# Will this change to a Trainium2 kernel pass its check?

The kernel runs 3 model parts in a row (gemma1b, dsv2, olmo1) on the 8 cores of one Trainium2 chip. It is written with Tile and Bass and kept as a source tree under src/, which a build step joins into one file. The check builds it, runs it in the instruction-level simulator with the race detector on, and compares the outputs with a reference. The source before the change passes.

## The change

~~~diff
--- a/src/schedule.py
+++ b/src/schedule.py
@@ -125,10 +125,14 @@
         g_ffn.lower_piece(env, g, 0, 9)
         r.scatter(4, g.partb[:])
         d_attn_out.run(env, d)
+        env.stream.gate()
+        env.stream.batch(*o_layer.loads(env, o)["k"][:2])
         d_ffn.prepare_lower(env, d)
         r.gather(2, d.h0[:])
         r.gather(3, d.h1[:])
         g_fold.run(env, g, second=True)
+        o_cache.run(env, o, 0)
+        o_cache.run(env, o, 1)
         env.nc.scalar.preload_act_table_set(SILU)
 def dsv2_ffn(env, d, o):
     d_ffn.pack(env, d)
@@ -136,7 +140,7 @@
     d_ffn.lift(env, d)
     env.stream.gate()
     env.stream.batch(*d_layer.lower_loads(env, d))
-    env.stream.batch(*o_layer.loads(env, o)["k"][:3])
+    env.stream.batch(o_layer.loads(env, o)["k"][2])
     d_ffn.lift_piece(env, d, 0, 2)
     d_ffn.lower(env, d)
 def tail(env, g, d, o, outs):
@@ -161,11 +165,12 @@
         r.to_rank0(6, g.nat[:48, :], g_output.place(y0))
         on_rank0(tc, lambda: nc.sync.dma_start(outs[0][:, :], y0[:, :]))
         nc.scalar.preload_act_table_set(SILU)
-        for tile in range(3, 6):
-            o_cache.run(env, o, tile - 3)
-            d_ffn.lift_piece(env, d, tile, tile + 1)
+        d_ffn.lift_piece(env, d, 3, 4)
+        o_cache.run(env, o, 2)
+        d_ffn.lift_piece(env, d, 4, 5)
+        o_cache.run(env, o, 3)
+        d_ffn.lift_piece(env, d, 5, 6)
         nc.scalar.preload_act_table_set(LOG_EXP)
-        o_cache.run(env, o, 3)
         o_token.run(env, o)
         o_output.residual(env, o)
         d_ffn.lower_piece(env, d, 0, 8)
~~~

## Review

The change moves two K cache loads and two o_cache.run calls to an earlier phase of src/schedule.py. In which order do the phases in src/schedule.py run?

~~~text
$ cat -n src/schedule.py | sed -n '1,80p'
1	import src.dsv2.attn_out as d_attn_out
2	import src.dsv2.entry as d_entry
3	import src.dsv2.ffn as d_ffn
4	import src.dsv2.fold as d_fold
5	import src.dsv2.keys as d_keys
6	import src.dsv2.latent as d_latent
7	import src.dsv2.layer as d_layer
8	import src.dsv2.mix as d_mix
9	import src.dsv2.output as d_output
10	import src.dsv2.plan as d_plan
11	import src.dsv2.queries as d_queries
12	import src.dsv2.scores as d_scores
13	import src.gemma1b.attn_out as g_attn_out
14	import src.gemma1b.entry as g_entry
15	import src.gemma1b.ffn as g_ffn
16	import src.gemma1b.fold as g_fold
17	import src.gemma1b.keys as g_keys
18	import src.gemma1b.layer as g_layer
19	import src.gemma1b.mix as g_mix
20	import src.gemma1b.output as g_output
21	import src.gemma1b.plan as g_plan
22	import src.gemma1b.queries as g_queries
23	import src.gemma1b.scores as g_scores
24	import src.olmo1.cache as o_cache
25	import src.olmo1.entry as o_entry
26	import src.olmo1.layer as o_layer
27	import src.olmo1.mix as o_mix
28	import src.olmo1.output as o_output
29	import src.olmo1.plan as o_plan
30	import src.olmo1.scores as o_scores
31	import src.olmo1.token as o_token
32	from src.common import setup
33	from src.common.consts import GELU, LOG_EXP, SILU
34	from src.common.env import Env
35	from src.common.exchange import Round, on_rank0
36	def run(tc, ins, outs, stack):
37	    nc = tc.nc
38	    env = Env(tc, ins, stack)
39	    g = env.arena.lay("gemma", g_plan.TABLE)
40	    d = env.arena.lay("dsv2", d_plan.TABLE)
41	    o = env.arena.lay("olmo", o_plan.TABLE)
42	    t = setup.place(nc, env.arena)
43	    with tc.manual_schedule():
44	        gemma_attention(env, g, d, t)
45	        gemma_ffn(env, g, d)
46	        dsv2_attention(env, d, g, o)
47	        dsv2_out(env, d, g, o)
48	        dsv2_ffn(env, d, o)
49	        tail(env, g, d, o, outs)
50	def gemma_attention(env, g, d, t):
51	    nc, tc, stream = env.nc, env.tc, env.stream
52	    nc.sync.dma_start(env.c.ident32[:], t.tables[:, 0:128])
53	    setup.load_first(nc, env.ins, env.c, t)
54	    pid = nc.sync.partition_id()
55	    g_entry.load(nc, env.ins, g, pid)
56	    setup.load_own(nc, env.ins, env.c, t, pid)
57	    *first, wo = g_layer.attention_loads(env, g)
58	    stream.run(first)
59	    with Round(tc, [g.hq[:], g.kvall[:], g.ysums0[:], g.ysums1[:], g.hall0[:], g.hall1[:]]) as r:
60	        g_entry.root(env, g)
61	        g_entry.run(env, g, t)
62	        r.scatter(0, g.hmine[:])
63	        setup.fill_first(nc, env.lanes, env.arena, env.c, t)
64	        g_keys.run(env, g)
65	        r.gather(1, g.kvo[:])
66	        setup.mask(nc, env.lanes, env.c, t)
67	        g_entry.residual(env, g)
68	        g_queries.run(env, g)
69	        stream.gate()
70	        stream.batch(*wo)
71	        lifts = g_layer.lift_loads(env, g)
72	        stream.run([load] for load in lifts[:2])
73	        setup.load_rest(nc, env.ins, env.c, t)
74	        g_scores.run(env, g)
75	        g_mix.run(env, g)
76	        r.scatter(2, g.yhead0[:])
77	        r.scatter(3, g.yhead1[:])
78	        g_attn_out.run(env, g)
79	        stream.gate()
80	        stream.batch(lifts[2])
~~~

Lines 1 to 80 showed the phase order gemma_attention, gemma_ffn, dsv2_attention, dsv2_out, dsv2_ffn, tail, and tiles placed by arena.lay from plan tables. What do lines 80 to 159 of src/schedule.py issue around the moved loads?

~~~text
$ cat -n src/schedule.py | sed -n '80,159p'
80	        stream.batch(lifts[2])
81	        r.gather(4, g.h20[:])
82	        r.gather(5, g.h21[:])
83	        setup.fill_rest(nc, env.lanes, env.arena, env.c, t)
84	def gemma_ffn(env, g, d):
85	    stream = env.stream
86	    stream.gate(ahead=True)
87	    stream.run(g_layer.lower_loads(env, g))
88	    more = d_layer.attention_loads(env, d)
89	    stream.batch(more["w_kv"])
90	    stream.batch(more["w_q"])
91	    d_ffn.prepare(env, d)
92	    g_ffn.first(env, g)
93	def dsv2_attention(env, d, g, o):
94	    nc, tc, stream = env.nc, env.tc, env.stream
95	    lifts = d_layer.lift_loads(env, d)
96	    with Round(tc, [g.sumsa0[:], g.sumsa1[:], d.hall0[:], d.hall1[:], d.latall[:]]) as r:
97	        r.scatter(0, g.parta0[:])
98	        r.scatter(1, g.parta1[:])
99	        d_layer.pack(env, d)
100	        g_ffn.lift_piece(env, g, 0, 4)
101	        nc.scalar.preload_act_table_set(LOG_EXP)
102	        g_fold.run(env, g, second=False)
103	        stream.gate()
104	        more = d_layer.attention_loads(env, d)
105	        stream.batch(more["w_lift"], *more["w_o"])
106	        d_entry.run(env, d)
107	        r.gather(2, d.h0[:])
108	        r.gather(3, d.h1[:])
109	        d_latent.run(env, d)
110	        r.gather(4, d.lat[:])
111	        nc.scalar.preload_act_table_set(GELU)
112	        g_ffn.lift_piece(env, g, 4, 7)
113	        d_keys.pack(env, d)
114	        d_queries.run(env, d)
115	        stream.gate()
116	        stream.batch(*lifts)
117	        d_keys.run(env, d)
118	    nc.scalar.preload_act_table_set(LOG_EXP)
119	    d_scores.run(env, d)
120	    d_mix.run(env, d)
121	def dsv2_out(env, d, g, o):
122	    with Round(env.tc, [d.sums0[:], d.sums1[:], d.hall20[:], d.hall21[:], g.sumsb[:]]) as r:
123	        r.scatter(0, d.part0[:])
124	        r.scatter(1, d.part1[:])
125	        g_ffn.lower_piece(env, g, 0, 9)
126	        r.scatter(4, g.partb[:])
127	        d_attn_out.run(env, d)
128	        d_ffn.prepare_lower(env, d)
129	        r.gather(2, d.h0[:])
130	        r.gather(3, d.h1[:])
131	        g_fold.run(env, g, second=True)
132	        env.nc.scalar.preload_act_table_set(SILU)
133	def dsv2_ffn(env, d, o):
134	    d_ffn.pack(env, d)
135	    d_ffn.pack_more(env, d)
136	    d_ffn.lift(env, d)
137	    env.stream.gate()
138	    env.stream.batch(*d_layer.lower_loads(env, d))
139	    env.stream.batch(*o_layer.loads(env, o)["k"][:3])
140	    d_ffn.lift_piece(env, d, 0, 2)
141	    d_ffn.lower(env, d)
142	def tail(env, g, d, o, outs):
143	    nc, tc, stream = env.nc, env.tc, env.stream
144	    y0, y1, y2 = g_output.buffer(env), d_output.buffers(env), o_output.buffer(env)
145	    into = [d.sumsa[:], o.hall[:], o.mixall[:], d.sumsb0[:], d.sumsb1[:], o.res[:], y0[:], y1[0][:], y1[1][:], y2[:]]
146	    with Round(tc, into) as r:
147	        r.scatter(0, d.parta[:])
148	        d_ffn.lift_piece(env, d, 2, 3)
149	        nc.scalar.preload_act_table_set(LOG_EXP)
150	        g_output.rows(env, g)
151	        d_fold.first(env, d)
152	        stream.gate()
153	        more = o_layer.loads(env, o)
154	        stream.batch(more["k"][3])
155	        stream.batch(*more["qkv"])
156	        stream.batch(*more["v"])
157	        stream.batch(*more["wo"])
158	        o_entry.run(env, o, d.y1t)
159	        r.gather(1, o.h[:])
~~~

Lines 1 to 80 of src/schedule.py showed that tiles of the three models come from one arena with the tables g_plan, d_plan and o_plan. What offsets does the olmo1 plan give its tiles, the K cache tiles among them?

~~~text
$ cat -n src/olmo1/plan.py | sed -n '1,80p'
1	from src.common.arena import BF16, F32, WEIGHT as W, WORK as A
2	TABLE = {
3	    **{f"k{i}": (W + 71232 + 6144 * i, [128, 24, 128], BF16) for i in range(4)},
4	    "v": (W + 46656, [128, 96, 128], BF16),
5	    "wq": (W + 95808, [128, 16, 256], BF16),
6	    "wk": (W + 104000, [128, 16, 256], BF16),
7	    "wv": (W + 138496, [128, 16, 256], BF16),
8	    "wo0": (W + 112192, [128, 8, 256], BF16),
9	    "wo1": (W + 146688, [128, 8, 256], BF16),
10	    "mean": (A + 11520, [128, 6], F32),
11	    "cen": (A + 11552, [128, 16, 6], F32),
12	    "cg": (A + 11936, [128, 16, 6], F32),
13	    "sq": (A + 12320, [128, 16, 6], BF16),
14	    "rs": (A + 12512, [128, 8], F32),
15	    "h": (A + 12544, [128, 16, 6], BF16),
16	    "hall": (A + 13280, [128, 8, 16, 6], BF16),
17	    "qk": (A + 14816, [128, 192], BF16),
18	    "turned": (A + 15200, [128, 192], F32),
19	    "qr": (A + 15968, [128, 192], BF16),
20	    "vt": (A + 16352, [128, 96], F32),
21	    "prod": (A + 16736, [128, 96], F32),
22	    "s": (A + 17120, [128, 96], F32),
23	    "st": (A + 17504, [128, 16], F32),
24	    "p": (A + 17568, [128, 128], BF16),
25	    "inv": (A + 17824, [128, 96], F32),
26	    "pt": (A + 18336, [128, 96], BF16),
27	    "new": (A + 18528, [128, 128], F32),
28	    "t": (A + 19040, [128, 96], F32),
29	    "mix": (A + 19424, [128, 2, 48], BF16),
30	    "mixall": (A + 52256, [128, 8, 2, 48], BF16),
31	    "res": (A + 30400, [128, 8, 2, 6], BF16),
32	    "resp": (A + 30592, [128, 2, 48], BF16),
33	    "x": (A + 30784, [128, 256], BF16),
34	    "y": (A + 31296, [128, 256], BF16),
35	}
~~~

Lines 24 and 25 of src/schedule.py showed that o_cache is src/olmo1/cache.py. Which tiles, PSUM banks and engines does its run function use?

~~~text
$ cat -n src/olmo1/cache.py | sed -n '1,80p'
1	from src.common.arena import half
2	from src.olmo1.config import CHUNK
3	def run(env, m, chunk, banks=(0, 1, 2)):
4	    nc, c, b = env.nc, env.c, [env.banks[i] for i in banks]
5	    keys = (m.k0, m.k1, m.k2, m.k3)[chunk]
6	    with env.lanes.section("olmo.cache", [keys, c.ident, *b]) as s:
7	        pe, act, dve = s.pe, s.act, s.dve
8	        freed = []
9	        for g, at in enumerate(range(0, CHUNK, 8)):
10	            bank = half(b[g % len(b)])
11	            if g >= len(b):
12	                line, count = freed[g - len(b)]
13	                nc.tensor.wait_ge(line.sem, count)
14	            for i in range(8):
15	                end = nc.tensor.transpose(bank[:, 128 * i : 128 * i + 128], keys[:, at + i, :], c.ident[:, :])
16	            full = pe.up(end)
17	            dst = keys[:, at : at + 8, :].rearrange("p n e -> p (n e)")
18	            if (g + chunk) % 2:
19	                nc.vector.wait_ge(pe.sem, full)
20	                freed.append((dve, dve.up(nc.vector.tensor_copy(dst, bank))))
21	            else:
22	                nc.scalar.wait_ge(pe.sem, full)
23	                freed.append((act, act.up(nc.scalar.copy(dst, bank))))
~~~

The olmo1 plan puts k0 at W + 71232 and k1 at W + 77376, each 24 * 128 * 2 = 6144 bytes, and cache.py lines 3 to 23 use env.banks 0, 1 and 2 with ident. Which dsv2 tiles overlap W + 71232 to W + 83520?

~~~text
$ cat -n src/dsv2/plan.py | sed -n '1,80p'
1	from src.common.arena import BF16, F32, WEIGHT as W, WORK as A
2	TABLE = {
3	    "wkv": (W + 69312, [128, 16, 576], BF16),
4	    "wq": (W + 87744, [128, 16, 384], BF16),
5	    "wqr": (W + 100032, [128, 16, 128], BF16),
6	    "lift": (W + 104128, [128, 4, 512], BF16),
7	    "wo": (W + 108224, [128, 2, 2048], BF16),
8	    "gate": (W + 116416, [128, 11040], BF16),
9	    "up": (W, [128, 11040], BF16),
10	    "down": (W + 22080, [128, 6, 2048], BF16),
11	    "wkr": (A + 25152, [128, 16, 128], BF16),
12	    "hall0": (W + 138496, [128, 8, 8, 32], BF16),
13	    "hall1": (W + 142592, [128, 8, 8, 32], BF16),
14	    "xg": (A + 13280, [128, 16, 32], F32),
15	    "sq": (A + 15328, [128, 16, 32], BF16),
16	    "lv": (A + 13280, [128, 4, 256], BF16),
17	    "h0": (A + 16352, [128, 8, 32], BF16),
18	    "h1": (A + 16864, [128, 8, 32], BF16),
19	    "rs": (A + 17376, [128, 32], F32),
20	    "lat": (A + 17504, [128, 5, 32], BF16),
21	    "latg": (A + 17824, [128, 4, 32], F32),
22	    "lsq": (A + 18336, [128, 4, 32], BF16),
23	    "lrs": (A + 18592, [128, 32], F32),
24	    "mix": (A + 18720, [128, 2, 256], BF16),
25	    "latall": (A + 29920, [128, 8, 5, 32], BF16),
26	    "q": (A + 32480, [128, 3, 256], BF16),
27	    "kn": (A + 34016, [128, 2, 256], BF16),
28	    "kr": (A + 35040, [128, 2, 256], BF16),
29	    "v": (A + 36064, [128, 2, 256], BF16),
30	    "t": (A + 47008, [128, 2, 256], F32),
31	    "sm": (W + 146688, [128, 4, 256], F32),
32	    "st": (A + 53888, [128, 16], F32),
33	    "p": (W + 138496, [128, 4, 256], BF16),
34	    "inv": (W + 140544, [128, 2, 256], F32),
35	    "pt": (W + 144640, [128, 2, 2, 256], BF16),
36	    "part0": (A + 37088, [128, 8, 8, 32], BF16),
37	    "part1": (A + 41184, [128, 8, 8, 32], BF16),
38	    "sums0": (A + 22848, [128, 8, 8, 32], BF16),
39	    "sums1": (A + 26944, [128, 8, 8, 32], BF16),
40	    "x1": (A + 32480, [128, 16, 32], F32),
41	    "hall20": (A + 3328, [128, 8, 8, 32], BF16),
42	    "hall21": (A + 7424, [128, 8, 8, 32], BF16),
43	    "ha0": (A + 17504, [128, 8, 48], BF16),
44	    "ha1": (A + 18272, [128, 8, 48], BF16),
45	    "hb": (A + 37088, [128, 16, 208], BF16),
46	    "act": (A + 34560, [128, 3, 208], F32),
47	    "hida": (A + 19744, [128, 6, 48], BF16),
48	    "hidb": (A, [128, 6, 208], BF16),
49	    "parta": (A + 23232, [128, 8, 16, 6], BF16),
50	    "sumsa": (A + 24768, [128, 8, 16, 6], BF16),
51	    "partb0": (A + 37920, [128, 8, 8, 26], BF16),
52	    "partb1": (A + 41248, [128, 8, 8, 26], BF16),
53	    "sumsb0": (A + 44576, [128, 8, 8, 26], BF16),
54	    "sumsb1": (A + 47904, [128, 8, 8, 26], BF16),
55	    "y1t": (A + 51232, [128, 16, 32], BF16),
56	    "nat0": (A + 23232, [128, 1024], BF16),
57	    "nat1": (A + 20736, [128, 1024], BF16),
58	}
~~~

Lines 127 to 141 of src/schedule.py showed env.stream.gate and env.stream.batch as the pair that admits loads. Which files and lines define gate, batch, run and section, and where are the banks made?

~~~text
$ grep -rnE 'def |^class |banks' src/common
src/common/arena.py:5:class Arena:
src/common/arena.py:6:    def __init__(self, nc, stack):
src/common/arena.py:11:        self.banks = [stack.enter_context(nc.psum_tensor(f"bank{i}", [128, 512], F32)) for i in range(8)]
src/common/arena.py:12:    def lay(self, prefix, table):
src/common/arena.py:21:def half(bank):
src/common/stream.py:1:class Stream:
src/common/stream.py:3:    def __init__(self, tc):
src/common/stream.py:7:    def tick(self):
src/common/stream.py:10:    def gate(self, ahead=False):
src/common/stream.py:12:    def batch(self, *loads):
src/common/stream.py:22:    def run(self, batches):
src/common/stream.py:25:def pieces(tensor, source, cuts, dst=None):
src/common/tables.py:2:def identity():
src/common/tables.py:4:def quarter_turn(half):
src/common/tables.py:12:def positions():
src/common/order.py:2:class Line:
src/common/order.py:3:    def __init__(self, sem):
src/common/order.py:5:    def up(self, ins):
src/common/order.py:9:class Section:
src/common/order.py:10:    def __init__(self, tc, name, sems, uses):
src/common/order.py:14:    def __enter__(self):
src/common/order.py:19:    def free(self, line, count, *tensors):
src/common/order.py:22:    def __exit__(self, *exc):
src/common/order.py:29:class Lanes:
src/common/order.py:31:    def __init__(self, tc):
src/common/order.py:34:    def section(self, name, uses):
src/common/setup.py:22:def place(nc, arena):
src/common/setup.py:27:def load_first(nc, ins, c, t):
src/common/setup.py:33:def load_own(nc, ins, c, t, pid):
src/common/setup.py:41:def load_rest(nc, ins, c, t):
src/common/setup.py:53:def gains(nc, dve, c, got, first, last):
src/common/setup.py:57:def fill_first(nc, lanes, arena, c, t):
src/common/setup.py:58:    b = arena.banks
src/common/setup.py:77:def mask(nc, lanes, c, t):
src/common/setup.py:87:def fill_rest(nc, lanes, arena, c, t):
src/common/setup.py:88:    b = arena.banks
src/common/consts.py:36:def gain(c, name):
src/common/leave.py:2:def rows(nc, s, banks, ident, src, tokens, tiles, out, first=()):
src/common/leave.py:9:            last = nc.tensor.transpose(half(banks[g])[:tokens, 128 * k : 128 * k + 128], src(at + k), ident[:, :])
src/common/leave.py:11:        dst, got = out[:tokens, 128 * at : 128 * (at + n)], half(banks[g])[:tokens, : 128 * n]
(76 lines in all)
~~~

The dsv2 table shows wkv from W + 69312 for 16 * 576 * 2 = 18432 bytes, to W + 87744, over k0 and k1 in full. The grep points to stream.py lines 1 to 25. What do gate and batch wait on?

~~~text
$ cat -n src/common/stream.py | sed -n '1,50p'
1	class Stream:
2	    DEPTH = 8
3	    def __init__(self, tc):
4	        self.tc, self.turn = tc, 0
5	        self.sems = [tc.alloc_semaphore(f"stream{i}") for i in range(self.DEPTH)]
6	        self.pace, self.ticks, self.need = tc.alloc_semaphore("pace"), 0, 0
7	    def tick(self):
8	        self.tc.nc.tensor.nop().then_inc(self.pace, 1)
9	        self.ticks += 1
10	    def gate(self, ahead=False):
11	        self.need = self.ticks + ahead
12	    def batch(self, *loads):
13	        sem = self.sems[self.turn % self.DEPTH]
14	        tensors = list({id(load[0]): load[0] for load in loads}.values())
15	        with self.tc.tile_critical(name=f"load{self.turn}", done={(sem, 16 * len(loads)): [t[:] for t in tensors]}):
16	            if self.need:
17	                self.tc.nc.sync.wait_ge(self.pace, self.need)
18	                self.need = 0
19	            for tensor, source, *dst in loads:
20	                self.tc.nc.sync.dma_start(dst[0] if dst else tensor[:], source).then_inc(sem, 16)
21	        self.turn += 1
22	    def run(self, batches):
23	        for loads in batches:
24	            self.batch(*loads)
25	def pieces(tensor, source, cuts, dst=None):
26	    dst = tensor[:] if dst is None else dst
27	    edges = [0, *cuts, source.shape[1]]
28	    return [(tensor, source[:, a:z, :], dst[:, a:z, :]) for a, z in zip(edges, edges[1:])]
~~~

The dsv2 plan showed wkv covering k0 and k1. Which lines of src read or load wkv, use k0 to k3, or use ident?

~~~text
$ grep -rnE 'wkv|\bk[0-3]\b|c\.ident\b|prepare_lower|pack_more' src
src/olmo1/output.py:6:    with env.lanes.section("olmo.residual", [m.res, m.resp, m.x, c.ident, b[4]]) as s:
src/olmo1/output.py:10:            last = nc.tensor.transpose(half(b[4])[:SEQS, 128 * n : 128 * n + 128], m.resp[:, n, :], c.ident[:, :])
src/olmo1/layer.py:7:        "k": [(t, k[:, CHUNK * i : CHUNK * i + CHUNK, :]) for i, t in enumerate((m.k0, m.k1, m.k2, m.k3))],
src/olmo1/cache.py:5:    keys = (m.k0, m.k1, m.k2, m.k3)[chunk]
src/olmo1/cache.py:6:    with env.lanes.section("olmo.cache", [keys, c.ident, *b]) as s:
src/olmo1/cache.py:15:                end = nc.tensor.transpose(bank[:, 128 * i : 128 * i + 128], keys[:, at + i, :], c.ident[:, :])
src/olmo1/scores.py:7:    keys = (m.k0, m.k1, m.k2, m.k3)
src/olmo1/scores.py:34:    with env.lanes.section("olmo.flip", [m.p, m.pt, m.new, c.ident, c.ident32, c.ones, b[2], b[4]]) as s:
src/olmo1/scores.py:35:        flipped = s.pe.up(nc.tensor.transpose(half(b[2])[:, :PAIRS], m.p[:PAIRS, :], c.ident[:PAIRS, :PAIRS]))
src/gemma1b/output.py:6:    with env.lanes.section("gemma.rows", [c.y0t, c.ident, m.nat, b[4], b[5]]) as s:
src/gemma1b/output.py:7:        leave.rows(env.nc, s, b[4:6], c.ident, lambda k: c.y0t[:, k, :], OWN, TILES, m.nat)
src/gemma1b/fold.py:9:    uses = [*(sums for _, _, sums in parts), m.fold, m.fsq, m.rs, m.x1, c.y0t, c.ident, c.ones, c.gain, c.eps, b[7], b[6]]
src/gemma1b/fold.py:13:            full = ffn.fold(nc, pe, c.ident, b[7][:, first * t : last * t], lambda r: sums[:, r, :, :], None if second or first else env.stream.tick)
src/gemma1b/scores.py:7:    uses = [m.qt, m.kvall, m.vt, m.v, m.sm, m.p, m.pt, m.st, c.mask1, c.ident, *b[:5]]
src/gemma1b/scores.py:19:                last = nc.tensor.transpose(half(b[4])[:, 256 * i + 128 * part : 256 * i + 128 * part + 128], m.vt[:, part, 128 * i : 128 * i + 128], c.ident[:, :])
src/gemma1b/scores.py:28:                last = nc.tensor.transpose(half(b[2 + g])[:, ROWS * i : ROWS * i + ROWS], m.p[:ROWS, g, 128 * i : 128 * i + 128], c.ident[:ROWS, :ROWS])
src/gemma1b/attn_out.py:6:    uses = [m.ysums0, m.ysums1, c.ident, m.sq, m.xg, m.rs, m.t, m.xt, m.x1, m.h20, m.h21, c.ones, c.gain, c.eps, b[6], b[7], b[5]]
src/gemma1b/attn_out.py:13:                    last = nc.tensor.matmul(place[:, i, a:z, :], c.ident[:, :], sums[:, 2 * h + i, :, :], start=h == 0, stop=h == HEADS - 1)
src/gemma1b/entry.py:10:    with lanes.section("gemma.root", [m.xo, m.sq, m.rs, c.ident, c.ident32, c.ones, c.eps, b[6], b[7]]) as s:
src/gemma1b/entry.py:15:        ident = dve.up(nc.vector.tensor_copy(c.ident[:], c.ident32[:]))
src/gemma1b/entry.py:19:            last = nc.tensor.transpose(half(b[6])[:, 48 * k : 48 * k + 48], spread[:, k, :], c.ident[:OWN, :OWN])
src/gemma1b/entry.py:46:    with env.lanes.section("gemma.residual", [m.xo, m.xt, c.ident, b[7]]) as s:
src/gemma1b/entry.py:48:            last = nc.tensor.transpose(half(b[7])[:, 48 * k : 48 * k + 48], m.xo[:OWN, 128 * k : 128 * k + 128], c.ident[:OWN, :OWN])
src/schedule.py:128:        d_ffn.prepare_lower(env, d)
src/schedule.py:135:    d_ffn.pack_more(env, d)
src/common/setup.py:59:    uses = [c.ident, c.gain, c.cos1, c.sin1, c.cosq, c.sinq, t.grow, t.own, t.query, b[0], b[2]]
src/common/setup.py:63:        rows = pe.up(nc.tensor.transpose(half(b[0])[:, 0:count], t.grow[:count, :], c.ident[:count, :count]))
src/common/setup.py:65:            last = nc.tensor.transpose(half(b[2])[:, 64 * i : 64 * i + 48], t.own[:48, i, :], c.ident[:48, :48])
src/common/setup.py:68:                last = nc.tensor.transpose(half(b[2])[:, at : at + 96], t.query[:96, i, k, :], c.ident[:96, :96])
src/common/setup.py:89:    uses = [c.ident, c.ones32, c.turn32, c.turn64, c.gain, c.mask2, c.cos2, c.sin2, c.pos, t.turns, t.grow2, t.key2, t.cs2, t.cs2r, b[1], b[3]]
src/common/setup.py:99:        rows = pe.up(nc.tensor.transpose(half(b[1])[:, 0:more], t.grow2[:more, :], c.ident[:more, :more]))
src/common/setup.py:103:                last = nc.tensor.transpose(half(b[3])[:, 256 * i + 128 * q : 256 * i + 128 * q + 128], t.cs2r[:, i, q, :, :].rearrange("p r d -> p (r d)"), c.ident[:, :])
src/dsv2/latent.py:6:    uses = [m.h0, m.h1, m.wkv, m.wkr, m.lat, m.latg, m.lsq, m.lrs, c.ones, c.gain, c.eps, b[5], b[6]]
src/dsv2/latent.py:11:                w = m.wkv[:, k, 128 * n : 128 * n + 128] if n < L else m.wkr[:, k, :]
src/dsv2/output.py:7:    with env.lanes.section("dsv2.rows", [m.y1t, c.ident, nat, bank]) as s:
src/dsv2/output.py:8:        leave.rows(env.nc, s, [bank], c.ident, lambda k: m.y1t[:, SPLIT * half + k, :], OWN, SPLIT, nat)
src/dsv2/layer.py:5:    loads = {name: (w, rows(env, name)) for w, name in ((m.wkv, "w_kv"), (m.wq, "w_q"), (m.lift, "w_lift"))}
src/dsv2/layer.py:10:    with env.lanes.section("dsv2.pack", [m.wq, m.wkv, m.wqr, m.wkr]) as s:
src/dsv2/layer.py:11:        kv = m.wkv[:, :, 512:576].unsqueeze(2).to_broadcast([128, 16, 2, 64])
src/dsv2/plan.py:3:    "wkv": (W + 69312, [128, 16, 576], BF16),
(49 lines in all)
~~~

wkv is read in src/dsv2/latent.py and in the pack of src/dsv2/layer.py, both run in dsv2_attention. The load goes through tile_critical with done at stream.py line 15. Which pages of docs describe tile_critical and done?

~~~text
$ grep -rnE 'done=|tile_critical' docs
(library or docs, not printed)
~~~

The src grep showed src/dsv2/latent.py listing wkv among its uses at line 6 and taking wkv at line 11. Does the section free wkv before its last read, and on which engine does the read run?

~~~text
$ cat -n src/dsv2/latent.py | sed -n '1,40p'
1	from src.common import norms
2	from src.common.consts import ALU, gain
3	from src.dsv2.config import LATENT_TILES as L, OWN, SPLIT, TILES
4	def run(env, m):
5	    nc, lanes, c, b = env.nc, env.lanes, env.c, env.banks
6	    uses = [m.h0, m.h1, m.wkv, m.wkr, m.lat, m.latg, m.lsq, m.lrs, c.ones, c.gain, c.eps, b[5], b[6]]
7	    with lanes.section("dsv2.latent", uses) as s:
8	        pe, act, dve = s.pe, s.act, s.dve
9	        for n in range(L + 1):
10	            for k in range(TILES):
11	                w = m.wkv[:, k, 128 * n : 128 * n + 128] if n < L else m.wkr[:, k, :]
12	                last = nc.tensor.matmul(b[5][:, OWN * n : OWN * n + OWN], w, (m.h0, m.h1)[k // SPLIT][:, k % SPLIT, :], start=k == 0, stop=k == TILES - 1)
13	        down = pe.up(last)
14	        y = b[5][:, : L * OWN].rearrange("p (n t) -> p n t", n=L)
15	        nc.scalar.wait_ge(pe.sem, down)
16	        sq = act.up(norms.squares(nc, m.lsq[:], y))
17	        nc.tensor.wait_ge(act.sem, sq)
18	        total = pe.up(norms.total(nc, c.ones, b[6][:, :OWN], lambda k: m.lsq[:, k, :], L))
19	        nc.vector.wait_ge(act.sem, sq)
20	        dve.up(nc.vector.tensor_copy(m.lat[:, L, :], b[5][:, L * OWN : L * OWN + OWN]))
21	        lg = dve.up(nc.vector.tensor_tensor(m.latg[:], y, norms.over_tokens(gain(c, "dsv2_g_c"), OWN), ALU.mult))
22	        root = norms.root(nc, s, m.lrs[:], b[6][:, :OWN], c.eps[:, 3:4], (pe, total))
23	        nc.vector.wait_ge(act.sem, root)
24	        nc.vector.wait_ge(dve.sem, lg)
25	        dve.up(nc.vector.tensor_tensor(m.lat[:, :L, :], m.latg[:], norms.over_tiles(m.lrs[:], L), ALU.mult))
~~~

latent.py line 12 reads wkv on the tensor engine, in a section that lists wkv and frees nothing early. The docs grep pointed to 02-tile.md lines 118 to 160. What do done values, entry waits and shared semaphores guarantee there?

~~~text
$ cat -n docs/trainium-docs/programming-models/02-tile.md | sed -n '82,161p'
(library or docs, not printed)
~~~

Lines 118 to 161 of 02-tile.md showed that, for a section with done=, Tile holds a body instruction back for earlier work on that instruction's own tensors, orders tensors placed by alloc_sbuf_tensor_at on shared bytes under different names as aliases (outside bodies and at their edges), and counts a listed semaphore from each section's entry. stream.py lines 7 to 18 showed that a gate makes the next batch wait on the pace semaphore, raised by a nop on the tensor engine in tick. Which lines of src/dsv2/attn_out.py set its sections, uses, banks, ticks and reads around the added gate?

~~~text
$ grep -rnE . src/dsv2/attn_out.py
1:from src.common import ffn, norms
2:from src.common.consts import ALU, gain
3:from src.dsv2.config import GEMMA_TILES as G, OWN, SPLIT, TILES
4:def run(env, m):
5:    nc, lanes, c, b = env.nc, env.lanes, env.c, env.banks
6:    uses = [m.sums0, m.sums1, m.x1, m.sq, m.xg, m.rs, m.h0, m.h1, c.y0t, c.ident, c.ones, c.gain, c.eps, b[6], b[7]]
7:    with lanes.section("dsv2.attn_out", uses) as s:
8:        pe, act, dve = s.pe, s.act, s.dve
9:        x = c.y0t[:, :, :OWN]
10:        edges = ((0, SPLIT, x[:, :SPLIT, :]), (SPLIT, G, x[:, SPLIT:G, :]), (G, TILES, x[:, : TILES - G, :]))
11:        y = b[7][:, : TILES * OWN].rearrange("p (n t) -> p n t", n=TILES)
12:        for i, sums in enumerate((m.sums0, m.sums1)):
13:            into = b[7][:, SPLIT * OWN * i : SPLIT * OWN * (i + 1)]
14:            full = ffn.fold(nc, pe, c.ident, into, lambda r: sums[:, r, :, :], None if i else env.stream.tick)
15:        nc.vector.wait_ge(pe.sem, full)
16:        for first, last, residual in edges:
17:            x1 = dve.up(nc.vector.tensor_tensor(m.x1[:, first:last, :], residual, y[:, first:last, :], ALU.add))
18:        nc.scalar.wait_ge(dve.sem, x1)
19:        sq = act.up(norms.squares(nc, m.sq[:], m.x1[:]))
20:        nc.vector.wait_ge(dve.sem, x1)
21:        xg = dve.up(nc.vector.tensor_tensor(m.xg[:], m.x1[:], norms.over_tokens(gain(c, "dsv2_g_m"), OWN), ALU.mult))
22:        nc.tensor.wait_ge(act.sem, sq)
23:        total = pe.up(norms.total(nc, c.ones, b[6][:, :OWN], lambda k: m.sq[:, k, :], TILES))
24:        root = norms.root(nc, s, m.rs[:], b[6][:, :OWN], c.eps[:, 2:3], (pe, total))
25:        nc.vector.wait_ge(act.sem, root)
26:        nc.vector.wait_ge(dve.sem, xg)
27:        for i, out in enumerate((m.h0, m.h1)):
28:            mine = m.xg[:, SPLIT * i : SPLIT * i + SPLIT, :]
29:            s.free(dve, dve.up(nc.vector.tensor_tensor(out[:], mine, norms.over_tiles(m.rs[:], SPLIT), ALU.mult)), out)
~~~

attn_out.py line 14 ticks on the tensor engine, and its section lists banks 6 and 7, no bank below 6. Does the changed kernel pass the check?

## Verdict

1. The change loads k0 and k1 and transposes them in dsv2_out, and reorders the tail.
2. Bytes: k0 and k1 span W+71232 to W+83520. Of the dsv2 plan, only wkv (W+69312 to W+87744) overlaps them. Its readers, the pack in layer.py and latent.py line 12 on the tensor engine, precede the load and list wkv, latent.py without an early free. Tile orders aliases at section edges, so the load waits. This risk weighs most and closes.
3. Pace: the new gate covers ticks already traced, the latest in attn_out.py line 14. That section precedes the load, so no wait points forward.
4. Counts: batches shift on their ring. done values count from entry and increments wait for the previous count, so shared semaphores stay ordered.
5. Banks 0 to 2: cache.py line 6 lists them; attn_out uses 6 and 7. Tile orders them.
6. Engine order: each moved transpose waits for a load ahead of it.
7. The likely outcome is a pass.

Forecast: passes.

## The check

~~~text
tile_stack_gemma1b_dsv2_olmo1.py: 49 modules, 1653 lines
Relative error of output 0 in the simulator: 5.006e-03
Relative error of output 1 in the simulator: 6.580e-03
Relative error of output 2 in the simulator: 7.499e-03
1 passed
~~~

## What the pass rests on

The changed kernel passed, with relative errors of 5.006e-03, 6.580e-03 and 7.499e-03. The safety likely rests most on each key load standing ahead of its transposes. What do the changed lines of dsv2_out and dsv2_ffn read exactly?

~~~text
$ cat -n src/schedule.py | sed -n '121,146p'
121	def dsv2_out(env, d, g, o):
122	    with Round(env.tc, [d.sums0[:], d.sums1[:], d.hall20[:], d.hall21[:], g.sumsb[:]]) as r:
123	        r.scatter(0, d.part0[:])
124	        r.scatter(1, d.part1[:])
125	        g_ffn.lower_piece(env, g, 0, 9)
126	        r.scatter(4, g.partb[:])
127	        d_attn_out.run(env, d)
128	        env.stream.gate()
129	        env.stream.batch(*o_layer.loads(env, o)["k"][:2])
130	        d_ffn.prepare_lower(env, d)
131	        r.gather(2, d.h0[:])
132	        r.gather(3, d.h1[:])
133	        g_fold.run(env, g, second=True)
134	        o_cache.run(env, o, 0)
135	        o_cache.run(env, o, 1)
136	        env.nc.scalar.preload_act_table_set(SILU)
137	def dsv2_ffn(env, d, o):
138	    d_ffn.pack(env, d)
139	    d_ffn.pack_more(env, d)
140	    d_ffn.lift(env, d)
141	    env.stream.gate()
142	    env.stream.batch(*d_layer.lower_loads(env, d))
143	    env.stream.batch(o_layer.loads(env, o)["k"][2])
144	    d_ffn.lift_piece(env, d, 0, 2)
145	    d_ffn.lower(env, d)
146	def tail(env, g, d, o, outs):
~~~

Lines 121 to 146 of src/schedule.py show the load of k0 and k1 at line 129 ahead of their sections at lines 134 and 135. Does the check fail when the load of k1 alone returns to line 143, behind its section at line 135?

The safety rests on the order of line 129 before lines 134 and 135: Tile derives the wait of each transpose for its keys from loads written earlier. k1 lies inside dsv2 wkv, so if its load moves behind its section, the transposes at cache.py line 15 find no load to wait for and read bytes last written through wkv. The simulator should stop at that read with the conflict between k1 and wkv. Tile should still order the later load behind the section, so no data race is expected.

~~~diff
--- a/src/schedule.py
+++ b/src/schedule.py
@@ -126,7 +126,7 @@
         r.scatter(4, g.partb[:])
         d_attn_out.run(env, d)
         env.stream.gate()
-        env.stream.batch(*o_layer.loads(env, o)["k"][:2])
+        env.stream.batch(*o_layer.loads(env, o)["k"][:1])
         d_ffn.prepare_lower(env, d)
         r.gather(2, d.h0[:])
         r.gather(3, d.h1[:])
@@ -140,7 +140,7 @@
     d_ffn.lift(env, d)
     env.stream.gate()
     env.stream.batch(*d_layer.lower_loads(env, d))
-    env.stream.batch(o_layer.loads(env, o)["k"][2])
+    env.stream.batch(*o_layer.loads(env, o)["k"][1:3])
     d_ffn.lift_piece(env, d, 0, 2)
     d_ffn.lower(env, d)
 def tail(env, g, d, o, outs):
~~~

Bad read: the build likely succeeds, and the simulator should stop in the first transpose of olmo.cache for chunk 1, saying that the read of olmo_k1 is potentially conflicting with dsv2_wkv. No race is likely to be reported.

~~~text
tile_stack_gemma1b_dsv2_olmo1.py: 49 modules, 1653 lines
Relative error of output 0 in the simulator: 5.006e-03
Relative error of output 1 in the simulator: 6.580e-03
Relative error of output 2 in the simulator: 1.610e-01
E   AssertionError: relative error 1.609749e-01 > 2e-2 in output 2
E   assert 0.16097485278589999 < 0.02
1 failed
~~~

## Why

In src/schedule.py the changed kernel loads k0 and k1 at line 129, ahead of their olmo.cache sections at lines 134 and 135. Each section transposes its key tile and copies the result back into the same tile (src/olmo1/cache.py, lines 15 to 23), so a load written after it brings in keys that the section has not transposed. Moving only k1's load behind its section raised output 2's relative error from 7.499e-03 to 1.610e-01, above 2e-2. That run bears out the load order; no run isolates the reuse of wkv's bytes, the pace gate or the banks.

The verdict held, but the try's forecast slipped in expecting a stop at a bad read of k1: the run reached the comparison.

In the versions that passed, each key load was written before its olmo.cache section; with k1's load after it, output 2 was wrong.

Read before the verdict: src/schedule.py:1-80, src/schedule.py:80-159, src/olmo1/plan.py:1-80, src/olmo1/cache.py:1-80, src/dsv2/plan.py:1-80, src/common/stream.py:1-50, src/dsv2/latent.py:1-40, docs/trainium-docs/programming-models/02-tile.md:82-161.
